# Will this change to a Trainium2 kernel pass its check?

The kernel runs 3 model parts in a row (bertl, olmo1, exaone) on the 8 cores of one Trainium2 chip. It is written with Tile and Bass and kept as a source tree under src/, which a build step joins into one file. The check builds it, runs it in the instruction-level simulator with the race detector on, and compares the outputs with a reference. The source before the change passes.

## The change

~~~diff
--- a/src/bertl/loads.py
+++ b/src/bertl/loads.py
@@ -19,8 +19,11 @@
         at = pid * g.tok + (256 if n == "A" else 0)
         for q in range(g.parts):
             k.nc.sync.dma_start(out=t[f"b_xo{n}"][q * g.tok : (q + 1) * g.tok, :], in_=k.ins["bertl_x"][bass.ds(at, g.tok), q * g.width : (q + 1) * g.width])
-    k.stream.feed("b_rows", [(t[f"b_{r}{n}"], spread(t[f"b_{r}{n}"], k.ins[f"bertl_{v}"], g)) for n, g in GROUPS for r, v in ROWS[:3]])
     k.stream.feed("b_wup", [(t["b_wup"], [(t["b_wup"][:], k.ins["bertl_w_up"][:, :].rearrange("(k p) c -> p k c", p=P))])])
     k.stream.feed("b_wdn", [(t["b_wdn"], [(t["b_wdn"][:], k.ins["bertl_w_down"][:, :].rearrange("(p j) c -> p j c", p=P))])])
-    k.stream.feed("b_rows2", [(t[f"b_{r}{n}"], spread(t[f"b_{r}{n}"], k.ins[f"bertl_{v}"], g)) for n, g in GROUPS for r, v in ROWS[3:]])
+def vectors(k):
+    for r, v in ROWS:
+        for n, g in GROUPS:
+            for dst, src in spread(k.t[f"b_{r}{n}"], k.ins[f"bertl_{v}"], g):
+                k.nc.gpsimd.dma_start(out=dst, in_=src)
 
--- a/src/common/order.py
+++ b/src/common/order.py
@@ -1,7 +1,7 @@
 from contextlib import contextmanager
 class Count:
     def __init__(self, tc, name):
-        self.sem, self.n = tc.alloc_semaphore(name), 0
+        self.sem, self.n, self.past = tc.alloc_semaphore(name), 0, 0
     def up(self, ins, by=1):
         ins.then_inc(self.sem, by)
         self.n += by
@@ -16,7 +16,7 @@
     @contextmanager
     def section(self, name):
         for c in self.counts:
-            c.n = 0
+            c.past, c.n = c.past + c.n, 0
         ends, done = [], {}
         with self.tc.tile_critical(name=name, done=done):
             yield ends
--- a/src/common/stream.py
+++ b/src/common/stream.py
@@ -10,7 +10,7 @@
             done = {}
             with self.k.tc.tile_critical(name=f"{name}{i}", done=done):
                 if gate and not i:
-                    queue.wait_ge(gate.sem, 1)
+                    queue.wait_ge(gate.sem, gate.past + gate.n + 1)
                 for tensor, parts in loads[i : i + RING]:
                     sem = self.sems[self.i % RING]
                     self.i += 1
--- a/src/schedule.py
+++ b/src/schedule.py
@@ -21,6 +21,7 @@
     t = k.t
     b_loads.first(k)
     consts.make(k.nc, t)
+    b_loads.vectors(k)
     o_loads.first(k)
     b_loads.second(k)
     o_loads.projections(k)
@@ -41,7 +42,6 @@
     o_fold.run(k, "v")
     o_loads.output(k, 0, 16, gate=k.pe[0])
     b_ffn.up(k, "A")
-    e_loads.past(k, "v")
     with meeting(k, [t[f"b_yg{i}"] for i in range(3)]) as m:
         for i in range(2):
             b_ffn.down(k, "A", 4 * i, 4 * i + 4, t[f"b_yp{i}"])
@@ -75,6 +75,7 @@
             gather(m, i, t[f"o_hg{n}"][:], t[f"o_ht{n}"][:])
     o_loads.down(k, gate=k.pe[0])
     e_loads.attention(k)
+    e_loads.past(k, "v")
     o_ffn.gate_up(k, "A", 0, 8)
     for buf, first, i, w in ((y0[0], 256, 64, 512), (y0[1], 0, 32, 256)):
         for q in range(1024 // w):
~~~

## Review

The change moves vector loads to the gpsimd queue, alters the gate wait value and moves the call e_loads.past. In which order does src/schedule.py call the loads, the gates and the compute before the change?

~~~text
$ cat -n src/schedule.py | sed -n '1,80p'
1	from src.bertl import attend as b_attend, close as b_close, ffn as b_ffn, flip as b_flip, loads as b_loads, out as b_out
2	from src.bertl import plan as b_plan
3	from src.bertl.config import GROUPS
4	from src.common import consts
5	from src.common.base import BF
6	from src.common.exchange import gather, gather_dram, meeting, scatter
7	from src.exaone import attend as e_attend, close as e_close, ffn as e_ffn, keys as e_keys, loads as e_loads, out as e_out
8	from src.exaone import plan as e_plan, qkv as e_qkv
9	from src.olmo1 import attend as o_attend, close as o_close, enter as o_enter, ffn as o_ffn, fold as o_fold, loads as o_loads, out as o_out
10	from src.olmo1 import plan as o_plan, qkv as o_qkv, tables as o_tables
11	LIFE = ["start", "b_flip", "b_qkv", "b_attend", "b_out", "e_keys", "b_up", "b_down", "b_close", "o_enter", "o_qkv", "o_attend", "o_out"]
12	LIFE += ["o_ffnA", "o_closeA", "e_qkv", "e_attend", "e_flip", "e_mix", "o_upB", "e_out", "e_norm", "e_ffn", "o_downB", "o_closeB", "e_close", "end"]
13	def place(k, arena):
14	    for table in (consts.table("start", "end"), b_plan.table(), o_plan.table(), e_plan.table()):
15	        arena.place(table, LIFE)
16	def run(k):
17	    bertl(k)
18	    olmo1(k)
19	    group_b(k)
20	def bertl(k):
21	    t = k.t
22	    b_loads.first(k)
23	    consts.make(k.nc, t)
24	    o_loads.first(k)
25	    b_loads.second(k)
26	    o_loads.projections(k)
27	    e_loads.past(k, "k")
28	    b_flip.run(k)
29	    o_tables.run(k)
30	    b_attend.run(k)
31	    with meeting(k, [t["b_got"]]) as m:
32	        scatter(m, 0, t["b_got"][:], t["b_mix"][:])
33	    o_fold.run(k, "q")
34	    b_out.project(k)
35	    with meeting(k, [t["b_xgA"], t["b_xgB"]]) as m:
36	        for i, (n, g) in enumerate(GROUPS):
37	            b_out.norm(k, n, g)
38	            gather(m, i, t[f"b_xg{n}"][:], t[f"b_x1t{n}"][:])
39	    e_keys.run(k)
40	    o_fold.run(k, "k")
41	    o_fold.run(k, "v")
42	    o_loads.output(k, 0, 16, gate=k.pe[0])
43	    b_ffn.up(k, "A")
44	    e_loads.past(k, "v")
45	    with meeting(k, [t[f"b_yg{i}"] for i in range(3)]) as m:
46	        for i in range(2):
47	            b_ffn.down(k, "A", 4 * i, 4 * i + 4, t[f"b_yp{i}"])
48	            scatter(m, i, t[f"b_yg{i}"][:], t[f"b_yp{i}"][:])
49	        b_ffn.up(k, "B")
50	        b_ffn.down(k, "B", 0, 8, t["b_yp2"])
51	        scatter(m, 2, t["b_yg2"][:], t["b_yp2"][:])
52	    b_close.run(k, "A", ["b_yg0", "b_yg1"])
53	    with meeting(k, [t["o_ng"]]) as m:
54	        o_enter.run(k)
55	        gather(m, 0, t["o_ng"][:], t["o_nt"][:])
56	    b_close.run(k, "B", ["b_yg2"])
57	    o_enter.residual(k)
58	def olmo1(k):
59	    t = k.t
60	    o_loads.gate_up(k, gate=k.pe[0])
61	    o_qkv.run(k)
62	    y0 = [k.nc.dram_tensor(f"y0{n}", [8, 128, w], BF) for n, w in (("A", 512), ("B", 256))]
63	    with meeting(k, y0) as m:
64	        for i, n in enumerate("AB"):
65	            gather_dram(m, i, y0[i][:, :, :], t[f"b_y0{n}"][:])
66	    o_loads.gain(k)
67	    o_attend.run(k)
68	    with meeting(k, [t["o_got0"], t["o_got1"]]) as m:
69	        for h in range(2):
70	            scatter(m, h, t[f"o_got{h}"][:], t[f"o_mix{h}"][:])
71	    o_out.project(k)
72	    with meeting(k, [t["o_hgA"], t["o_hgB"]]) as m:
73	        for i, n in enumerate("AB"):
74	            o_out.norm(k, n)
75	            gather(m, i, t[f"o_hg{n}"][:], t[f"o_ht{n}"][:])
76	    o_loads.down(k, gate=k.pe[0])
77	    e_loads.attention(k)
78	    o_ffn.gate_up(k, "A", 0, 8)
79	    for buf, first, i, w in ((y0[0], 256, 64, 512), (y0[1], 0, 32, 256)):
80	        for q in range(1024 // w):
~~~

src/schedule.py feeds output, gate_up and down with gate=k.pe[0]. src/common/order.py is touched by the change. How do Count and section work there before the change?

~~~text
$ cat -n src/common/order.py | sed -n '1,31p'
1	from contextlib import contextmanager
2	class Count:
3	    def __init__(self, tc, name):
4	        self.sem, self.n = tc.alloc_semaphore(name), 0
5	    def up(self, ins, by=1):
6	        ins.then_inc(self.sem, by)
7	        self.n += by
8	        return self.n
9	class Kit:
10	    def __init__(self, tc, ins, outs):
11	        self.tc, self.nc, self.ins, self.outs = tc, tc.nc, ins, outs
12	        for name, n in (("pe", 4), ("ac", 4), ("ve", 5), ("po", 3)):
13	            setattr(self, name, [Count(tc, f"{name}{i}") for i in range(n)])
14	        self.counts = [*self.pe, *self.ac, *self.ve, *self.po]
15	        self.t = {}
16	    @contextmanager
17	    def section(self, name):
18	        for c in self.counts:
19	            c.n = 0
20	        ends, done = [], {}
21	        with self.tc.tile_critical(name=name, done=done):
22	            yield ends
23	            for c in self.counts:
24	                if c.n:
25	                    done[c.sem, c.n] = []
26	            for c, n, tensors in ends:
27	                done.setdefault((c.sem, n), []).extend(x[:] for x in tensors)
28	def end(ends, count, *tensors, at=None):
29	    ends.append((count, count.n if at is None else at, tensors))
30	def after(engine, count):
31	    engine.wait_ge(count.sem, count.n)
~~~

src/common/order.py resets c.n to 0 per section. src/common/stream.py is touched by the change too. Which queue issues the loads there, and how is the gate waited for?

~~~text
$ cat -n src/common/stream.py | sed -n '1,21p'
1	RING = 24
2	class Stream:
3	    def __init__(self, k):
4	        self.k, self.i = k, 0
5	        self.sems = [k.tc.alloc_semaphore(f"load{i}") for i in range(RING)]
6	    def feed(self, name, loads, queue=None, gate=None):
7	        nc = self.k.nc
8	        queue = queue or nc.sync
9	        for i in range(0, len(loads), RING):
10	            done = {}
11	            with self.k.tc.tile_critical(name=f"{name}{i}", done=done):
12	                if gate and not i:
13	                    queue.wait_ge(gate.sem, 1)
14	                for tensor, parts in loads[i : i + RING]:
15	                    sem = self.sems[self.i % RING]
16	                    self.i += 1
17	                    for dst, src in parts:
18	                        queue.dma_start(out=dst, in_=src).then_inc(sem, 16)
19	                    done[sem, 16 * len(parts)] = [tensor[:]]
20	def spread(dst, vec, g):
21	    return [(dst[q * g.tok : (q + 1) * g.tok, :], vec[q * g.width : (q + 1) * g.width].partition_broadcast(g.tok)) for q in range(g.parts)]
~~~

src/common/stream.py waits for 1 inside its own tile_critical. First hazard: whether a wait for past + n + 1 can be met. Which pages of docs/ describe done= or the start value of a semaphore in a section?

~~~text
$ grep -rnE 'done=|tile_critical' docs
(library or docs, not printed)
~~~

The grep pointed to docs/trainium-docs/programming-models/02-tile.md lines 118 to 160 for sections with done=; line 147 states that values count from the section's entry. Do these lines say that a wait in the body is also rebased, and what holds for a semaphore used without being listed in done=?

~~~text
$ cat -n docs/trainium-docs/programming-models/02-tile.md | sed -n '116,166p'
(library or docs, not printed)
~~~

Line 147 counts values from the section's entry, line 157 has Tile add the entry count of a listed semaphore to the body's own wait_ge, and line 162, on waits with a register value, speaks of semaphores that an earlier section lists; the lines leave open whether k.pe[0], which the done= of src/common/stream.py omits, is rebased. Second hazard: the moved past(v). Which tiles, queue and gate does src/exaone/loads.py use?

~~~text
$ cat -n src/exaone/loads.py | sed -n '1,16p'
1	from src.common.base import P
2	from src.exaone.config import B
3	def past(k, n, gate=None):
4	    src = k.ins[f"exaone_{n}_past"][:, 0, :, :].rearrange("b (p c) e -> p b (c e)", p=P)
5	    k.stream.feed(f"e_{n}p", [(k.t[f"e_{n}p{i}"], [(k.t[f"e_{n}p{i}"][:].rearrange("p b c e -> p b (c e)"), src[:, 4 * i : 4 * i + 4])]) for i in range(4)], gate=gate)
6	def small(k):
7	    t, I = k.t, k.ins
8	    k.stream.feed("e_gqk", [(t["e_gqk"], [(t["e_gqk"][:, i, :], I["exaone_g_qn" if i < 4 else "exaone_g_kn"][:].partition_broadcast(B)) for i in range(5)])])
9	    k.stream.feed("e_cs", [(t["e_cs"], [(t["e_cs"][:, i, :], I[f"exaone_{n}"][0, :].partition_broadcast(B)) for i, n in enumerate(("cos", "sin"))])])
10	def tiles(k, name, src):
11	    k.stream.feed(name, [(k.t[name], [(k.t[name][:], k.ins[src][:, :].rearrange("(k p) c -> p k c", p=P))])])
12	def attention(k):
13	    t = k.t
14	    parts = [(t["e_w"][:, :, c : c + m], k.ins[f"exaone_w_{n}"][:, :].rearrange("(k p) c -> p k c", p=P)) for n, c, m in (("q", 0, 256), ("k", 256, 64), ("v", 320, 64))]
15	    k.stream.feed("e_w", [(t["e_w"], parts)])
16	    tiles(k, "e_wo", "exaone_w_o")
~~~

src/exaone/loads.py lines 3 to 5 feed e_vp0 to e_vp3 on the default queue, nc.sync, without a gate, using four ring slots. Where in src/ are the e_vp tiles placed and read?

~~~text
$ grep -rnE 'e_(v|k|\{n\})p|vp\{|e_vp' src
src/exaone/plan.py:4:    rows = [(f"e_kp{i}", (69 + 4 * i) * KB, (P, 4, 8, 64), BF, "start", "e_keys") for i in range(4)]
src/exaone/plan.py:6:    rows += [(f"e_vp{i}", (19 + 4 * i) * KB, (P, 4, 8, 64), BF, "b_down", "e_mix") for i in range(4)]
src/exaone/loads.py:5:    k.stream.feed(f"e_{n}p", [(k.t[f"e_{n}p{i}"], [(k.t[f"e_{n}p{i}"][:].rearrange("p b c e -> p b (c e)"), src[:, 4 * i : 4 * i + 4])]) for i in range(4)], gate=gate)
src/exaone/attend.py:81:                ins = nc.tensor.matmul(bank[0:64, 4 * b : 4 * b + 4], t[f"e_vp{b // 4}"][:, b % 4, c, :], t["e_pT"][:, c, 4 * b : 4 * b + 4], start=False, stop=b == B - 1 and c == 7, skip_group_check=True)
src/exaone/attend.py:87:        end(ends, pe, t["e_vn"], t["e_pn"], t["e_pT"], *(t[f"e_vp{i}"] for i in range(4)))
src/exaone/keys.py:13:                src = t[f"e_kp{u // 2}"][:, 2 * (u % 2) + i // 4, 2 * (i % 4) : 2 * (i % 4) + 2, :].rearrange("p c e -> p (c e)")
src/exaone/keys.py:23:        end(ends, flipped, *(t[f"e_kp{i}"] for i in range(4)), t["ident"])
~~~

src/exaone/plan.py line 6 places e_vp0 to e_vp3 from 19 KB, 4 KB apart, with LIFE from b_down to e_mix, and src/exaone/attend.py line 81 reads them. Rebasing of the unlisted gate still rests on 02-tile.md lines 157 and 162. What follows the down gate in src/schedule.py, and which later calls could still raise k.pe[0]?

~~~text
$ cat -n src/schedule.py | sed -n '76,144p'
76	    o_loads.down(k, gate=k.pe[0])
77	    e_loads.attention(k)
78	    o_ffn.gate_up(k, "A", 0, 8)
79	    for buf, first, i, w in ((y0[0], 256, 64, 512), (y0[1], 0, 32, 256)):
80	        for q in range(1024 // w):
81	            k.nc.sync.dma_start(out=k.outs[0][first : first + 8 * i, q * w : (q + 1) * w].rearrange("(r i) c -> r i c", i=i), in_=buf[:, q * i : (q + 1) * i, :])
82	    with meeting(k, [t["o_yg0"], t["o_yg1"]]) as m:
83	        for c in range(2):
84	            o_ffn.down(k, "A", 8 * c, 8 * c + 8)
85	            scatter(m, c, t[f"o_yg{c}"][:], t[f"o_yp{c}"][:])
86	def send_rows(k, n):
87	    y1 = k.nc.dram_tensor(f"y1{n}", [8, 128, 512], BF)
88	    with meeting(k, [y1]) as m:
89	        gather_dram(m, 0, y1[:, :, :], k.t[f"o_y1{n}"][:])
90	    return y1
91	def store_rows(k, n, y1):
92	    for q in range(4):
93	        dst = k.outs[1][:, q * 512 : q * 512 + 512].rearrange("(r n i) c -> n r i c", n=2, i=32)
94	        k.nc.sync.dma_start(out=dst["AB".index(n)], in_=y1[:, q * 32 : q * 32 + 32, :])
95	def group_b(k):
96	    t = k.t
97	    e_loads.small(k)
98	    o_ffn.gate_up(k, "B", 0, 1)
99	    o_close.run(k, "A")
100	    with meeting(k, [t["e_xg"]], "e") as m:
101	        e_qkv.enter(k)
102	        gather(m, 0, t["e_xg"][:], t["e_xs"][:])
103	    o_ffn.gate_up(k, "B", 1, 3)
104	    e_qkv.run(k)
105	    o_ffn.gate_up(k, "B", 3, 4)
106	    e_attend.turn(k)
107	    o_ffn.gate_up(k, "B", 4, 5)
108	    e_attend.scores(k)
109	    e_loads.tiles(k, "e_wg", "exaone_w_gate")
110	    o_ffn.gate_up(k, "B", 5, 6)
111	    e_attend.flip(k)
112	    o_ffn.gate_up(k, "B", 6, 7)
113	    e_attend.mix(k)
114	    e_loads.tiles(k, "e_wu", "exaone_w_up")
115	    o_ffn.gate_up(k, "B", 7, 8)
116	    e_loads.tiles(k, "e_wd", "exaone_w_down")
117	    with meeting(k, [t["e_parts0"]], "e") as m:
118	        e_out.partial(k, "a", "e_wo", 2, "e_mT")
119	        gather(m, 0, t["e_parts0"][:], t["e_part"][:])
120	    with meeting(k, [t["o_yg0"]]) as m:
121	        o_ffn.down(k, "B", 0, 4)
122	        o_ffn.down(k, "B", 4, 8)
123	        scatter(m, 0, t["o_yg0"][:], t["o_yp0"][:])
124	    e_out.total(k, "a", "e_parts0")
125	    o_ffn.down(k, "B", 8, 10)
126	    e_out.add_norm(k, "a", 16)
127	    o_ffn.down(k, "B", 10, 12)
128	    e_ffn.run(k)
129	    o_ffn.down(k, "B", 12, 14)
130	    with meeting(k, [t["e_parts1"]], "e") as m:
131	        e_out.partial(k, "m", "e_wd", 4, "e_hid")
132	        gather(m, 0, t["e_parts1"][:], t["e_part"][:])
133	    with meeting(k, [t["o_yg1"]]) as m:
134	        o_ffn.down(k, "B", 14, 16)
135	        scatter(m, 0, t["o_yg1"][:], t["o_yp1"][:])
136	    y1a = send_rows(k, "A")
137	    e_out.total(k, "m", "e_parts1")
138	    e_out.add_norm(k, "m", 32)
139	    o_close.run(k, "B")
140	    y1b = send_rows(k, "B")
141	    e_close.run(k)
142	    store_rows(k, "A", y1a)
143	    k.nc.sync.dma_start(out=k.outs[2][:, :], in_=t["e_row"][:].rearrange("i h p c -> i (h p c)"))
144	    store_rows(k, "B", y1b)
~~~

After the down gate at line 76, SP also carries e_w, e_wo and the moved e_vp loads, and the next increments come from o_ffn.gate_up A at line 78, before o_ffn.down A at line 84. If the entry count is added, the down gate needs the past total plus one further increments. How many increments of k.pe[0] does o_ffn.gate_up give, and does o_ffn.down wait for the gated loads?

~~~text
$ cat -n src/olmo1/ffn.py | sed -n '1,53p'
1	from src.common.base import ACT, ALU, P
2	from src.common.order import end
3	def gate_up(k, name, lo, hi):
4	    nc, t = k.nc, k.t
5	    gated, upped = k.pe[0], k.pe[1]
6	    acted, done = k.ac[0], k.ve[0]
7	    hg, hid, sg = t[f"o_hg{name}"], t["o_hid"], t["o_sg"]
8	    with k.section(f"o_up{name}{lo}") as ends:
9	        for i, j in enumerate(range(lo, hi)):
10	            pair = k.bank[2 * (j % 2)], k.bank[2 * (j % 2) + 1]
11	            for bank, n, count, free in ((pair[0], "g", gated, acted), (pair[1], "u", upped, done)):
12	                if i >= 2:
13	                    nc.tensor.wait_ge(free.sem, i - 1)
14	                for kt in range(16):
15	                    q, b = divmod(kt, 4)
16	                    at = b * P + q * 32
17	                    ins = nc.tensor.matmul(bank[:, 0:256], t[f"o_w{n}{kt // 2}"][:, kt % 2, j * P : (j + 1) * P], hg[:, :, at : at + 32], start=kt == 0, stop=kt == 15)
18	                count.up(ins)
19	            nc.scalar.wait_ge(gated.sem, i + 1)
20	            if i >= 2:
21	                nc.scalar.wait_ge(done.sem, i - 1)
22	            acted.up(nc.scalar.activation(sg[:, j % 2, :], pair[0][:, 0:256], ACT.Silu))
23	            nc.vector.wait_ge(upped.sem, i + 1)
24	            nc.vector.wait_ge(acted.sem, i + 1)
25	            done.up(nc.vector.tensor_tensor(hid[:, j, :], pair[1][:, 0:256], sg[:, j % 2, :], ALU.mult))
26	        end(ends, upped, hg, *(t[f"o_w{n}{i}"] for n in "gu" for i in range(8)))
27	        used = {j % 2 for j in range(lo, hi)}
28	        end(ends, acted, *(k.bank[2 * u] for u in used))
29	        end(ends, done, hid, sg, *(k.bank[2 * u + 1] for u in used))
30	def down(k, name, lo, hi):
31	    nc, t = k.nc, k.t
32	    made, by_ve, by_ac = k.pe[2], k.ve[1], k.ac[1]
33	    hid, out = t["o_hid"], t[f"o_yp{lo // 8}"]
34	    to = out[:].rearrange("p s (b c) -> p s b c", c=32)
35	    with k.section(f"o_down{name}{lo}") as ends:
36	        for i, c in enumerate(range(lo, hi)):
37	            bank = k.bank[i % 4]
38	            if i >= 4:
39	                nc.tensor.wait_ge(*((by_ve if i % 2 else by_ac).sem, (i - 4) // 2 + 1))
40	            for j in range(8):
41	                ins = nc.tensor.matmul(bank[:, 0:256], t[f"o_wd{j}"][:, c * P : (c + 1) * P], hid[:, j, :], start=j == 0, stop=j == 7)
42	            made.up(ins)
43	            src = bank[:, 0:256].rearrange("p (s c) -> p s c", s=8)
44	            if i % 2:
45	                nc.vector.wait_ge(made.sem, i + 1)
46	                by_ve.up(nc.vector.tensor_copy(to[:, :, c % 8, :], src))
47	            else:
48	                nc.scalar.wait_ge(made.sem, i + 1)
49	                by_ac.up(nc.scalar.copy(to[:, :, c % 8, :], src))
50	        end(ends, made, hid, *(t[f"o_wd{j}"] for j in range(8)))
51	        n = min(hi - lo, 4)
52	        end(ends, by_ve, out, *(k.bank[i] for i in range(1, n, 2)))
53	        end(ends, by_ac, out, *(k.bank[i] for i in range(0, n, 2)))
~~~

src/olmo1/ffn.py line 18 gives hi - lo = 8 increments of pe[0] for gate_up A, and the matmul of down at line 41 reads o_wd. The count before the output gate also decides whether a rebased wait can be met. How many increments of k.pe[0] does the section of src/bertl/flip.py give before that gate?

~~~text
$ cat -n src/bertl/flip.py | sed -n '1,25p'
1	from src.common.base import BF, P
2	from src.common.order import end
3	def flip(k, i, bank):
4	    for kt in range(8):
5	        ins = k.nc.tensor.transpose(bank[:, kt * P : (kt + 1) * P], k.t[f"b_x{i}"][:, kt::8], k.t["ident"][:])
6	    return ins
7	def target(k, i):
8	    return k.t[f"b_xt{i // 3}"][:, :, i % 3 * P : (i % 3 + 1) * P]
9	def run(k):
10	    nc, t = k.nc, k.t
11	    flipped, by_ve, by_ac = k.pe[0], k.ve[0], k.ac[0]
12	    with k.section("b_flip") as ends:
13	        for i in range(3):
14	            bank = k.bank[i][:].bitcast(BF)
15	            flipped.up(flip(k, i, bank))
16	            src = bank.rearrange("p (k c) -> p k c", k=8)
17	            if i == 1:
18	                nc.scalar.wait_ge(flipped.sem, i + 1)
19	                by_ac.up(nc.scalar.copy(target(k, i), src))
20	            else:
21	                nc.vector.wait_ge(flipped.sem, i + 1)
22	                by_ve.up(nc.vector.tensor_copy(target(k, i), src))
23	            end(ends, flipped, t[f"b_x{i}"], t["ident"])
24	        end(ends, by_ve, t["b_xt0"], k.bank[0], k.bank[2])
25	        end(ends, by_ac, t["b_xt0"], k.bank[1])
~~~

src/bertl/flip.py raises pe[0] three times. The moved e_loads.past(v) and the gates meet on the SP queue with the loads of src/olmo1/loads.py. Which tiles does each gated load write there, and on which queue?

~~~text
$ cat -n src/olmo1/loads.py | sed -n '1,27p'
1	from src.common.base import P
2	from src.common.stream import spread
3	from src.olmo1.config import G
4	def first(k):
5	    t, I = k.t, k.ins
6	    for i, n in enumerate(("cos", "sin")):
7	        src = I[f"olmo1_{n}"][:, :].rearrange("(t p) e -> p t e", p=P)
8	        k.stream.feed("o_cs", [(t[f"o_cs{i}"], [(t[f"o_cs{i}"][:, :, h * 64 : h * 64 + 64], src) for h in range(2)])])
9	    vecs = [(t["vecs"][16 * i : 16 * i + 16, :], I[n][:].rearrange("(k p) -> k p", p=P)) for i, n in enumerate(("olmo1_g_a", "exaone_g_a2", "exaone_g_m2"))]
10	    k.stream.feed("vecs", [(t["vecs"], vecs)])
11	def projections(k):
12	    k.stream.feed("o_raw", [(k.t[f"o_raw{n}"], [(k.t[f"o_raw{n}"][:], k.ins[f"olmo1_w_{n}"][:, :].rearrange("(k p) c -> p k c", p=P))]) for n in "qkv"])
13	def output(k, lo, hi, gate=None):
14	    wo = k.ins["olmo1_w_o"]
15	    k.stream.feed(f"o_wo{lo}", [(k.t[f"o_wo{i}"], [(k.t[f"o_wo{i}"][:], wo[i * P : (i + 1) * P, :])]) for i in range(lo, hi)], gate=gate)
16	def gate_up(k, gate=None):
17	    loads = []
18	    for i in range(8):
19	        for n, s in (("g", "w_gate"), ("u", "w_up")):
20	            src = k.ins[f"olmo1_{s}"][i * 256 : (i + 1) * 256, :].rearrange("(k p) c -> p k c", p=P)
21	            loads.append((k.t[f"o_w{n}{i}"], [(k.t[f"o_w{n}{i}"][:], src)]))
22	    k.stream.feed("o_wgu", loads, gate=gate)
23	def gain(k):
24	    k.stream.feed("o_gm", [(k.t["o_gm"], spread(k.t["o_gm"], k.ins["olmo1_g_m"], G))])
25	def down(k, gate=None):
26	    wd = k.ins["olmo1_w_down"]
27	    k.stream.feed("o_wd", [(k.t[f"o_wd{j}"], [(k.t[f"o_wd{j}"][:], wd[j * P : (j + 1) * P, :])]) for j in range(8)], gate=gate)
~~~

src/olmo1/loads.py puts o_wo, the gate and up weights and o_wd on default SP. For the threshold of the down gate the earlier increments matter: how many does the up function of src/bertl/ffn.py give k.pe[0]?

~~~text
$ cat -n src/bertl/ffn.py | sed -n '1,42p'
1	from src.bertl.config import A, B
2	from src.common.base import ACT, P
3	from src.common.order import end
4	def up(k, name):
5	    nc, t, g = k.nc, k.t, A if name == "A" else B
6	    made, done = k.pe[0], k.ac[0]
7	    xg, hid, n = t[f"b_xg{name}"], t[f"b_hid{name}"], 8 * g.tok
8	    with k.section(f"b_up{name}") as ends:
9	        for j in range(4):
10	            bank = k.bank[j]
11	            for kt in range(8):
12	                q, b = divmod(kt, g.width // P)
13	                at = b * P + q * g.tok
14	                ins = nc.tensor.matmul(bank[:, 0:n], t["b_wup"][:, kt, j::4], xg[:, :, at : at + g.tok], start=kt == 0, stop=kt == 7)
15	            made.up(ins)
16	            nc.scalar.wait_ge(made.sem, j + 1)
17	            done.up(nc.scalar.activation(hid[:, j, :], bank[:, 0:n], ACT.Gelu_apprx_tanh, bias=t["b_bup"][:, j : j + 1], scale=1.0))
18	        end(ends, made, xg, t["b_wup"])
19	        end(ends, done, hid, t["b_bup"], *k.bank[0:4])
20	def down(k, name, lo, hi, out):
21	    nc, t, g = k.nc, k.t, A if name == "A" else B
22	    made, by_ve, by_ac = k.pe[1], k.ve[0], k.ac[1]
23	    hid, n = t[f"b_hid{name}"], 8 * g.tok
24	    to = out[:].rearrange("p s (b c) -> p s b c", c=g.tok)
25	    with k.section(f"b_down{name}{lo}") as ends:
26	        for i, c in enumerate(range(lo, hi)):
27	            bank = k.bank[4 + i % 4]
28	            if i >= 4:
29	                nc.tensor.wait_ge(*((by_ve if i % 2 else by_ac).sem, (i - 4) // 2 + 1))
30	            for j in range(4):
31	                ins = nc.tensor.matmul(bank[:, 0:n], t["b_wdn"][:, j, c * P : (c + 1) * P], hid[:, j, :], start=j == 0, stop=j == 3)
32	            made.up(ins)
33	            src = bank[:, 0:n].rearrange("p (s c) -> p s c", s=8)
34	            if i % 2:
35	                nc.vector.wait_ge(made.sem, i + 1)
36	                by_ve.up(nc.vector.tensor_copy(to[:, :, i, :], src))
37	            else:
38	                nc.scalar.wait_ge(made.sem, i + 1)
39	                by_ac.up(nc.scalar.copy(to[:, :, i, :], src))
40	        end(ends, made, t["b_wdn"], hid)
41	        end(ends, by_ve, out, *k.bank[4:8])
42	        end(ends, by_ac, out, *k.bank[4:8])
~~~

src/bertl/ffn.py line 15 gives four per up. Whether an unlisted wait is rebased was not shown, so the gate stays open on that rule. The load-order hazard of e_vp closed on printed lines. The weighing falls on the absolute reading of the gate, under which it waits for one further increment. Does the changed kernel pass the check?

## Verdict

1. The change sends the row tiles through gpsimd, moves e_loads.past(v) behind e_loads.attention, and raises the gate wait from 1 to gate.past + gate.n + 1.
2. e_vp: src/exaone/plan.py line 6 keeps the bytes from b_down to e_mix; src/exaone/attend.py line 81 reads them. The feed in src/common/stream.py line 19 lists them, and the moved load still precedes e_attend.mix at src/schedule.py line 113.
3. Gate: src/common/stream.py line 19 lists load semaphores, not k.pe[0]. 02-tile.md line 157 adds the entry count of a listed semaphore to a body's own wait; whether that reaches a body that omits it was not shown. This hazard is open.
4. If it does, the down gate needs at least 3 + 4 + 4 + 1 = 12 further increments (flip.py line 13, bertl/ffn.py line 9 twice), but o_ffn.gate_up A gives 8 before o_ffn.down A needs o_wd: deadlock.
5. If it does not, the gate waits for the next increment, which for down comes from o_ffn.gate_up A, whose weights are fed earlier on SP. This is judged more likely: the kernel likely passes.

Forecast: passes.

## The check

~~~text
tile_stack_bertl_olmo1_exaone.py: 37 modules, 1447 lines
Relative error of output 0 in the simulator: 4.859e-03
Relative error of output 1 in the simulator: 7.565e-03
Relative error of output 2 in the simulator: 1.094e-02
1 passed
~~~

## What the pass rests on

The kernel passed, with output errors of 0.0049, 0.0076 and 0.0109; by item 4 of the verdict a rebased down gate would have hung, so the pass speaks against rebasing. For a test of the gate value the sum past + n must equal the true count. Does any line of src/ increment a semaphore outside Count.up?

~~~text
$ grep -rnE 'then_inc|alloc_semaphore|c\.n\b|\.past\b' src
src/schedule.py:28:    e_loads.past(k, "k")
src/schedule.py:78:    e_loads.past(k, "v")
src/common/stream.py:5:        self.sems = [k.tc.alloc_semaphore(f"load{i}") for i in range(RING)]
src/common/stream.py:13:                    queue.wait_ge(gate.sem, gate.past + gate.n + 1)
src/common/stream.py:18:                        queue.dma_start(out=dst, in_=src).then_inc(sem, 16)
src/common/order.py:4:        self.sem, self.n, self.past = tc.alloc_semaphore(name), 0, 0
src/common/order.py:6:        ins.then_inc(self.sem, by)
src/common/order.py:19:            c.past, c.n = c.past + c.n, 0
src/common/order.py:24:                if c.n:
src/common/order.py:25:                    done[c.sem, c.n] = []
~~~

The grep lists one then_inc on a Count, src/common/order.py line 6, which also adds to n; its pattern does not cover every use of a count's sem. With no other increment past + n is the true total of k.pe[0], and the pass speaks likely for an absolute gate value. Does a gate target of nine further increments, one more than gate_up A gives, stop the run?

The down gate at src/common/stream.py line 13 is safe as its target lies one increment past the total, which o_ffn.gate_up A supplies before o_ffn.down A needs o_wd. gate_up A with range 0 to 8 supplies 8 increments of k.pe[0] (src/olmo1/ffn.py lines 9 and 18). With + 9 in place of + 1, SP should still wait for the ninth, which PE would give in gate_up B after down A, while down A waits on PE for o_wd behind that gate: a deadlock.

~~~diff
--- a/src/common/stream.py
+++ b/src/common/stream.py
@@ -10,7 +10,7 @@
             done = {}
             with self.k.tc.tile_critical(name=f"{name}{i}", done=done):
                 if gate and not i:
-                    queue.wait_ge(gate.sem, gate.past + gate.n + 1)
+                    queue.wait_ge(gate.sem, gate.past + gate.n + 9)
                 for tensor, parts in loads[i : i + RING]:
                     sem = self.sems[self.i % RING]
                     self.i += 1
~~~

Likely a deadlock: SP should wait on the semaphore pe0 at the down gate in src/common/stream.py line 13, and PE should wait for o_wd at o_ffn.down A in src/olmo1/ffn.py, likely reported by the run with semaphore names.

~~~text
tile_stack_bertl_olmo1_exaone.py: 37 modules, 1447 lines
E   concourse.bass_interp.DeadlockException: Deadlock detected!
Core 6 deadlocked waiting for Sem101 (pe0), sem=57 is_ge 58 in I-6717
Core 6 deadlocked waiting for Sem103 (pe2), sem=19 is_ge 20 in I-6761
Core 6 deadlocked waiting for Sem103 (pe2), sem=19 is_ge 21 in I-6763
Core 6 deadlocked waiting for Sem127 (load10), sem=48 is_ge 64 in I-6759
Core 6 deadlocked waiting for Sem106 (ac1), sem=20 is_ge 24 in I-6786
(cores stuck: [0, 1, 2, 3, 4, 5, 6, 7]; every core's waits and its program are in check.log)
1 failed
~~~

## Why

The down gate, waited for in src/common/stream.py line 13, is met because its target, gate.past + gate.n + 1, lies one above the pe0 increments counted so far, and o_ffn.gate_up A supplies 8 more ahead of o_ffn.down A, which reads o_wd. The run with + 9 bears this out: it hung with pe0 at 57 against a target of 58. Those numbers fit a total of 49 before the gate and a target taken as written; an added entry count would have given 107. The runs do not isolate the gpsimd row loads or the moved e_vp loads. In these runs the kernel held when the increments ahead of o_ffn.down A reached the down gate's target, and hung when that target needed one more.

Read before the verdict: src/schedule.py:1-80, src/common/order.py:1-31, src/common/stream.py:1-21, docs/trainium-docs/programming-models/02-tile.md:116-166, src/exaone/loads.py:1-16, src/schedule.py:76-144, src/olmo1/ffn.py:1-53, src/bertl/flip.py:1-25, src/olmo1/loads.py:1-27, src/bertl/ffn.py:1-42.
